# Will this change to a Trainium2 kernel pass its check?

The kernel runs 3 model parts in a row (tinystar, lstm, stablelm) on the 8 cores of one Trainium2 chip. It is written with Tile and Bass and kept as a source tree under src/, which a build step joins into one file. The check builds it, runs it in the instruction-level simulator with the race detector on, and compares the outputs with a reference. The source before the change passes.

## The change

~~~diff
--- a/src/common/stream.py
+++ b/src/common/stream.py
@@ -1,11 +1,28 @@
+import math
 from src.common.order import SYNC
 RING, DEPTH = 3, 3
 class Stream:
     def __init__(self, env):
-        self.env, self.count, self.gate = env, 0, None
+        self.env, self.count, self.gate, self.queue = env, 0, None, []
         self.ring = [[env.tc.alloc_semaphore(f"stream{i}_{j}") for j in range(DEPTH)] for i in range(RING)]
     def hold(self, inst):
         self.gate = inst
+    def later(self, loads):
+        self.queue.append(loads)
+    def pump(self, megabytes, after=None):
+        if after is not None:
+            self.hold(after)
+        while self.queue and megabytes > 0:
+            load = next(self.queue[0], None)
+            if load is None:
+                self.queue.pop(0)
+                continue
+            megabytes -= sum(math.prod(part.shape) for part, _, _ in load[1]) * 2e-6
+            self.issue([load])
+    def need(self, tiles, count):
+        while len(tiles) < count:
+            assert self.queue, "a load is missing from the queue"
+            self.pump(0.1)
     def issue(self, loads):
         for tile, parts in loads:
             pieces = [piece for part in parts for piece in cut(*part)]
--- a/src/lstm/layer.py
+++ b/src/lstm/layer.py
@@ -1,7 +1,7 @@
 from src.common.types import BF16, P
 from src.lstm import config as c
 from src.lstm.load import Weights, first_state
-from src.lstm.output import Slices, WholeBlock
+from src.lstm.output import Slices
 from src.lstm.step import Gates, advance
 class Lstm:
     def __init__(self, env, ins):
@@ -41,8 +41,6 @@
     def finish(self, i, gates):
         state = advance(self.env, gates, self.cell)
         self.env.exchange.gather(self.trail[:, :, i * c.SEQS : (i + 1) * c.SEQS], state[:])
-    def whole(self, j, banks):
-        return WholeBlock(self.env, self.w, j, banks)
     def slice_loads(self):
         self.slices = Slices(self.env, self.w)
         return self.slices.loads(self.ins, self.x)
--- a/src/lstm/load.py
+++ b/src/lstm/load.py
@@ -17,16 +17,11 @@
             out=self.pick[:], in_=self.pick[:], pattern=[[-1, 4], [0, c.PAIR]], compare_op=ALU.is_equal,
             fill=0.0, base=0, channel_multiplier=1,
         )
-        self.rows = arena.tile("l.rows", [1, c.HIDDEN], BF16)
-        nc.gpsimd.dma_start(out=self.rows[:], in_=self.ins["lstm_b_o"].rearrange("(n p) -> n p", n=1))
     def gate_loads(self):
         self.w_back = self.env.arena.tile("l.wback", [P, c.KB, 4, P], BF16)
         self.w_in = self.env.arena.tile("l.win", [P, c.KB, 4, P], BF16)
         for t, name in ((self.w_back, "lstm_w_back"), (self.w_in, "lstm_w_in")):
             yield t, [(t[:, :, i, :], blocks(self.ins[name][:, self.gate_cols(gate)]), 1) for i, gate in enumerate(c.GATES)]
-    def out_loads(self):
-        self.w_o = self.env.arena.tile("l.wo", [P, c.KB, c.HIDDEN], BF16)
-        yield self.w_o, [(self.w_o[:], blocks(self.ins["lstm_w_o"]), 8)]
 def first_state(env, ins):
     nc, arena, eye = env.nc, env.arena, env.consts.ident[0 : c.SEQS, 0 : c.SEQS]
     raw = arena.tile("l.h0raw", [c.SEQS, c.HIDDEN], BF16)
--- a/src/lstm/output.py
+++ b/src/lstm/output.py
@@ -1,36 +1,14 @@
 from src.common.stream import blocks
 from src.common.types import BF16, F32, P
 from src.lstm import config as c
-def add_x(env, out, x, j, k, source=None):
+def add_x(env, out, x, j):
     for n in range(2):
         half, slot = divmod(c.SKIP + 2 * j + n, c.SLOTS)
-        src = source[:, half, slot, :] if source is not None else x[half][:, slot, k % c.X_BLOCKS, :]
         rows = slice(n * c.CHUNK, (n + 1) * c.CHUNK)
-        env.nc.tensor.matmul(out[rows], lhsT=src, rhs=env.consts.ident[:], start=False, stop=True, skip_group_check=True)
-class WholeBlock:
-    def __init__(self, env, w, j, banks):
-        self.env, self.w, self.j = env, w, j
-        self.acc = [env.arena.bank(b, [P, 512], F32, "rows") for b in banks]
-    def residual(self, x):
-        for half, acc in enumerate(self.acc):
-            cols = slice(half * 512, (half + 1) * 512)
-            self.env.nc.tensor.matmul(acc[:], lhsT=self.env.consts.ones[0:1, :], rhs=self.w.rows[0:1, cols], start=True, stop=True)
-            for k in range(4):
-                add_x(self.env, acc[:, k * P : (k + 1) * P], x, self.j, 4 * half + k)
-    def trail(self, half, blocks, trail):
-        cols = slice(half * 512, (half + 1) * 512)
-        for k in blocks:
-            rows = trail[:, k, self.j * P : (self.j + 1) * P]
-            self.env.nc.tensor.matmul(self.acc[half][:], lhsT=rows, rhs=self.w.w_o[:, k, cols], start=False, stop=True, skip_group_check=True)
-    def store(self, half, out):
-        cols = slice(half * 512, (half + 1) * 512)
-        if half:
-            self.env.nc.scalar.copy(out[:, cols], self.acc[half][:])
-        else:
-            self.env.nc.vector.tensor_copy(out[:, cols], self.acc[half][:])
+        env.nc.tensor.matmul(out[rows], lhsT=x[:, half, slot, :], rhs=env.consts.ident[:], start=False, stop=True, skip_group_check=True)
 class Slices:
     def __init__(self, env, w):
-        self.env, self.w = env, w
+        self.env, self.w, self.there = env, w, []
     def loads(self, ins, x):
         env, at = self.env, self.env.ds(self.env.pid * P, P)
         self.w_o = env.arena.tile("l.wos", [P, c.KB, P], BF16)
@@ -39,12 +17,14 @@
         yield self.row, [(self.row[:], ins["lstm_b_o"][at].rearrange("(n p) -> n p", n=1), 1)]
         self.x = env.arena.tile("l.slice", [P, 2, c.SLOTS, c.CHUNK], BF16)
         mine = [half[:, :, env.ds(env.pid % c.X_BLOCKS, 1), :].rearrange("p r one t -> p r (one t)") for half in x]
+        self.there.append(self.x)
         yield self.x, [(self.x[:, i], src, 1) for i, src in enumerate(mine)]
     def block(self, j, trail, bank):
         env, nc = self.env, self.env.nc
+        env.stream.need(self.there, 1)
         acc = env.arena.bank(bank, [P, P], F32, "slice")
         nc.tensor.matmul(acc[:], lhsT=env.consts.ones[0:1, :], rhs=self.row[:], start=True, stop=True)
-        add_x(env, acc[:], None, j, 0, source=self.x)
+        add_x(env, acc[:], self.x, j)
         for k in range(c.KB):
             rows = trail[:, k, j * P : (j + 1) * P]
             nc.tensor.matmul(acc[:], lhsT=rows, rhs=self.w_o[:, k, :], start=False, stop=True, skip_group_check=True)
--- a/src/lstm/plan.py
+++ b/src/lstm/plan.py
@@ -5,8 +5,6 @@
     return [
         Region("l.win", c.KB * 512 * 2, "t1.att", "values"),
         Region("l.wback", c.KB * 512 * 2, "t1.att", "values"),
-        Region("l.wo", c.KB * c.HIDDEN * 2, "t1.att", "early"),
-        Region("l.rows", c.HIDDEN * 2, "begin", "early"),
         Region("l.gates", 128 * 2, "begin", "values"),
         Region("l.pick", 4 * c.PAIR * 2, "begin", "values"),
         Region("l.h0raw", c.HIDDEN * 2, "begin", "begin"),
@@ -17,9 +15,10 @@
         Region("l.x0", x, "t1.up", "early"),
         Region("l.x1", x, "t1.up", "values"),
         Region("l.trail", c.KB * c.ROWS * 2, "t1.up", "end"),
-        Region("l.slice", 2 * c.SLOTS * c.CHUNK * 2, "early", "end"),
+        Region("l.slice", 2 * c.SLOTS * c.CHUNK * 2, "hand", "end"),
+        Region("l.mine", 128 * 2, "hand", "early"),
         Region("l.part", 5 * 128 * 2, "values", "end"),
-        Region("l.wos", c.KB * 128 * 2, "early", "end"),
+        Region("l.wos", c.KB * 128 * 2, "hand", "end"),
         Region("l.bos", 128 * 2, "begin", "end"),
     ]
 
--- a/src/lstm/step.py
+++ b/src/lstm/step.py
@@ -26,7 +26,7 @@
         cols = slice((i % 2) * c.SEQS, (i % 2 + 1) * c.SEQS)
         for g in range(4):
             for k in range(c.KB):
-                self.add(self.acc[g // 2][:, g % 2, cols], self.w.w_back[:, k, g, :], state(k))
+                self.last = self.add(self.acc[g // 2][:, g % 2, cols], self.w.w_back[:, k, g, :], state(k))
         return [acc[:, :, cols] for acc in self.acc]
 def advance(env, gates, cell):
     nc = env.nc
--- a/src/schedule.py
+++ b/src/schedule.py
@@ -1,4 +1,5 @@
 from contextlib import ExitStack
+from itertools import islice
 from src.common import consts
 from src.common.arena import Arena
 from src.common.env import Env
@@ -15,6 +16,7 @@
 from src.tinystar import plan as tinystar_plan
 from src.tinystar.layer import TinyStar
 STAGES = ["begin", "t0.att", "t0.up", "t0.down", "t1.att", "t1.up", "t1.down", "hand", "early", "qkv", "scores", "values", "end"]
+WINDOW = 1.1
 STATE = 5.9
 def regions():
     return consts.regions() + tinystar_plan.regions() + lstm_plan.regions() + stablelm_plan.regions()
@@ -43,14 +45,15 @@
     stable.begin()
     stream.issue(w[1].up_loads())
     tiny.mlp_up(0)
-    stream.issue(w[1].down_loads())
+    down = w[1].down_loads()
+    stream.issue(islice(down, 3))
     tiny.mlp_down(0)
     stream.hold(tiny.project(1))
+    stream.issue(down)
     stream.issue(lstm.w.gate_loads())
-    stream.issue(lstm.w.out_loads())
     stream.issue(stable.keys.loads("t1.att"))
     tiny.attend(1)
-    env.exchange.open(lstm.shared() + stable.shared() + homes, 15)
+    env.exchange.open(lstm.shared() + stable.shared() + homes, 16)
     stream.issue(stable.keys.loads("t1.up"))
     tiny.mlp_up(1)
     stream.issue(stable.keys.loads("t1.down"))
@@ -59,32 +62,27 @@
     nc, rows = env.nc, tiny.result()
     weave = Weave(env, 7)
     part = env.arena.tile("l.part", [P, 5, P], BF16)
-    def store_x(x):
-        nc.scalar.dma_start(out=outs[1][0:P, :], in_=x[:, 0:1024])
     def recurrence():
         lstm.open_pair(0)
         gates = lstm.recur(0)
         nc.scalar.preload_act_table_set("exp_and_others")
         yield 3.0
         yield Wait(6.5)
-        env.stream.hold(lstm.drive(steps=1, first=0))
-        for loads in (stable.keys.loads("hand"), stable.w.qkv_loads(), lstm.slice_loads()):
-            env.stream.issue(loads)
+        here = lstm.drive(steps=1, first=0)
+        env.stream.pump(WINDOW, after=here)
         lstm.finish(0, gates)
         yield 2.5
         lstm.drive(steps=1, first=1)
         yield 2.5
         yield Wait(3.4)
         for i in range(1, lstm_config.STEPS):
-            lstm.finish(i, lstm.recur(i))
+            gates = lstm.recur(i)
+            env.stream.pump(WINDOW if i + 1 < lstm_config.STEPS else 1e9, after=lstm.gates.last)
+            lstm.finish(i, gates)
             yield 1.8
             wait = STATE
             if i == 1:
-                nc.scalar.dma_start(out=y0[:, 0, :], in_=rows[:])
-                env.exchange.to_first(y0, rows[:])
-                block = lstm.whole(0, (4, 5))
-                block.residual(lstm.x)
-                weave.add(1, stablelm(block), STATE)
+                weave.add(1, stablelm(), STATE)
             if i == 6:
                 weave.add(2, others(), STATE + 1.5)
             if i % 2 and i + 1 < lstm_config.STEPS:
@@ -94,23 +92,34 @@
                 wait -= 3.2
             yield Wait(wait)
         yield from row_slices(env, lstm, part, y1, range(5, 6))
-    def stablelm(block):
-        yield from stable.start(block, store_x, lstm.trail)
+    def stablelm():
+        mine = env.arena.tile("l.mine", [P, P], BF16)
+        nc.vector.tensor_copy(mine[:], lstm.slice_block(0, 4)[:])
+        env.exchange.gather(stable.x[:].rearrange("b (r n) -> b r n", r=8), mine[:])
+        yield 1.0
+        yield Wait(5.5)
+        nc.scalar.dma_start(out=outs[1][0:P, :], in_=stable.x[:])
+        yield from stable.start()
         for _ in keys:
             pass
         yield from stable.attention()
         yield from stable.finish(outs[2])
     def others():
+        nc.scalar.dma_start(out=y0[:, 0, :], in_=rows[:])
+        env.exchange.to_first(y0, rows[:])
         yield from row_slices(env, lstm, part, y1, range(1, 5))
         store_tokens(env, y0, outs[0])
         store_rows(env, y1, outs[1], 1, 5)
     with by_hand(env.tc):
         lstm.take(rows)
         stable.open()
+        for loads in (stable.keys.loads("hand"), stable.w.qkv_loads(), lstm.slice_loads(), stable.value_loads("hand")):
+            env.stream.later(loads)
         keys = stable.keys.turn()
         weave.add(0, recurrence())
         weave.add(3, keys)
         weave.run()
+        env.stream.pump(1e9)
         store_rows(env, y1, outs[1], 5, 6)
 def row_slices(env, lstm, part, home, blocks):
     for j in blocks:
--- a/src/stablelm/config.py
+++ b/src/stablelm/config.py
@@ -9,6 +9,6 @@
 RES = 4
 PIECES = 16
 PER = SEQS // PIECES
-KEYS_BY = (("t1.att", 3), ("t1.up", 7), ("t1.down", 12), ("hand", 16))
-VALUES_BY = (("qkv", 3), ("scores", 14), ("values", 16))
+KEYS_BY = (("t1.att", 6), ("t1.up", 9), ("t1.down", 12), ("hand", 16))
+VALUES_BY = (("hand", 4), ("scores", 14), ("values", 16))
 
--- a/src/stablelm/layer.py
+++ b/src/stablelm/layer.py
@@ -10,35 +10,28 @@
         self.keys, self.values = Keys(env, ins["stablelm_k_past"]), []
     def shared(self):
         self.all = self.env.arena.tile("s.all", [P, 8, 2, c.SEQS], BF16)
-        return [self.all[:], self.ys]
+        self.x = self.env.arena.tile("s.x", [P, c.HALF], BF16)
+        return [self.all[:], self.ys, self.x[:]]
     def begin(self):
         self.w.biases()
     def open(self):
         self.qz = self.env.arena.tile("s.qz", [P, c.HEADS, 2, c.SEQS], BF16)
         self.env.nc.gpsimd.memset(self.qz[:], 0.0)
-    def start(self, block, store_x, trail):
-        env, nc, w = self.env, self.env.nc, self.w
-        x = env.arena.tile("s.x", [P, c.WIDTH], BF16)
-        for half in range(2):
-            for k in range(0, 8, 4):
-                block.trail(half, range(k, k + 4), trail)
-                yield 1.1
-            block.store(half, x)
-        store_x(x)
-        env.stream.issue(self.value_loads("qkv"))
-        nc.gpsimd.tensor_copy(x[:, c.HALF :], x[:, 0 : c.HALF])
+    def start(self):
+        env, nc, w, x = self.env, self.env.nc, self.w, self.x
         self.res = env.arena.tile("s.res", [P, c.SHARD], BF16)
-        nc.scalar.dma_start(out=self.res[:], in_=x[:, env.ds(env.pid * c.SHARD, c.SHARD)])
+        nc.scalar.dma_start(out=self.res[:], in_=x[:, env.ds(env.pid % 4 * c.SHARD, c.SHARD)])
         hat = qkv.norm_rows(env, x)
         yield Wait(5.0)
         h = qkv.norm_turned(env, w, hat)
         yield 0.5
         yield Wait(2.4)
+        env.stream.need(w.qkv, 4)
         qk, self.val = yield from qkv.project(env, w, h)
         qkv.rotate(env, w, qk)
         dup = qkv.double_queries(env, qk)
         self.snew = qkv.new_scores(env, qk)
-        env.stream.issue(self.value_loads("scores"))
+        env.stream.later(self.value_loads("scores"))
         yield Wait(2.4)
         qkv.turn_queries(env, dup, self.qz)
         yield 0.4
@@ -48,8 +41,8 @@
         sc = yield from attend.scores(env, self.qz, self.keys.pieces)
         pz = env.arena.tile("s.pz", [P, 2, c.HEADS, 2, c.SEQS], BF16)
         nc.gpsimd.memset(pz[:], 0.0)
-        env.stream.issue(self.value_loads("values"))
-        env.stream.issue(w.out_loads())
+        env.stream.later(self.value_loads("values"))
+        env.stream.later(w.out_loads())
         yield Wait(0.8)
         s = attend.turn_scores(env, sc)
         yield 1.1
@@ -59,15 +52,17 @@
         half = attend.new_values(env, pnew, self.val)
         yield 1.6
         yield Wait(1.4)
+        env.stream.need(self.values, c.PIECES)
         accs = yield from attend.products(env, self.values, pz)
         mix = attend.combine(env, accs, half)
         env.exchange.gather(self.all[:].rearrange("p r k b -> p r (k b)"), mix[:].rearrange("p k b -> p (k b)"))
         yield Wait(7.5)
     def finish(self, out):
         env, nc = self.env, self.env.nc
+        env.stream.need(self.w.o, 1)
         acc = env.arena.bank(5, [P, c.SHARD], F32, "y")
         for k in range(c.KB):
-            nc.tensor.matmul(acc[:], lhsT=self.all[:, k // 2, k % 2, :], rhs=self.w.o[:, k, :], start=k == 0, stop=k == c.KB - 1)
+            nc.tensor.matmul(acc[:], lhsT=self.all[:, k // 2, k % 2, :], rhs=self.w.o[0][:, k, :], start=k == 0, stop=k == c.KB - 1)
         y = env.arena.tile("s.y", [P, c.SHARD], BF16)
         nc.vector.tensor_add(y[:], acc[:], self.res[:])
         yield 2.5
--- a/src/stablelm/load.py
+++ b/src/stablelm/load.py
@@ -3,7 +3,7 @@
 from src.stablelm import config as c
 class Weights:
     def __init__(self, env, ins):
-        self.env, self.ins = env, ins
+        self.env, self.ins, self.qkv, self.o = env, ins, [], []
     def biases(self):
         nc, arena, ins = self.env.nc, self.env.arena, self.ins
         self.rows = arena.tile("s.rows", [1, 3, c.SHARD], BF16)
@@ -24,11 +24,15 @@
         self.turn = arena.tile("s.turn", [P, 2, c.TURN], F32)
         nc.vector.tensor_copy(self.turn[:], spread[:])
     def qkv_loads(self):
-        self.qkv = self.env.arena.tile("s.wqkv", [P, c.KB, 3, c.SHARD], BF16)
-        yield self.qkv, [(self.qkv[:, :, i, :], blocks(self.ins[f"stablelm_w_{n}"]), 4) for i, n in enumerate("qkv")]
+        for q in range(4):
+            t = self.env.arena.tile(f"s.wqkv{q}", [P, c.KB // 4, 3, c.SHARD], BF16)
+            rows = slice(q * c.WIDTH // 4, (q + 1) * c.WIDTH // 4)
+            self.qkv.append(t)
+            yield t, [(t[:, :, i, :], blocks(self.ins[f"stablelm_w_{n}"][rows]), 1) for i, n in enumerate("qkv")]
     def out_loads(self):
-        self.o = self.env.arena.tile("s.wo", [P, c.KB, c.SHARD], BF16)
-        yield self.o, [(self.o[:], blocks(self.ins["stablelm_w_o"]), 4)]
+        t = self.env.arena.tile("s.wo", [P, c.KB, c.SHARD], BF16)
+        self.o.append(t)
+        yield t, [(t[:], blocks(self.ins["stablelm_w_o"]), 4)]
 def cache_piece(env, past, name, i):
     tile = env.arena.tile(name, [P, c.PER, 256], BF16)
     rows = past[i * c.PER : (i + 1) * c.PER].rearrange("b h s e -> b (h s e)").rearrange("b (p f) -> p b f", p=P)
@@ -46,6 +50,7 @@
     def turn(self):
         env, nc, turns = self.env, self.env.nc, 0
         for i in range(c.PIECES):
+            env.stream.need(self.pieces, i + 1)
             for n in range(0, c.PER, 4):
                 turned = env.arena.bank(self.BANKS[turns % 2], [P, 4, 256], BF16, "kt")
                 part = self.pieces[i][:, n : n + 4, :]
--- a/src/stablelm/plan.py
+++ b/src/stablelm/plan.py
@@ -3,13 +3,12 @@
 def regions():
     piece = c.PER * 256 * 2
     out = [
-        Region("s.wqkv", c.KB * 3 * c.SHARD * 2, "hand", "qkv"),
         Region("s.wo", c.KB * c.SHARD * 2, "values", "end"),
         Region("s.rows", 3 * c.SHARD * 2, "begin", "qkv"),
         Region("s.stack", 128 * 2, "begin", "begin"),
         Region("s.cols", 32 * 4, "begin", "qkv"),
         Region("s.turn", 2 * c.TURN * 4, "begin", "qkv"),
-        Region("s.x", c.WIDTH * 2, "early", "end"),
+        Region("s.x", c.HALF * 2, "t1.up", "end"),
         Region("s.hat", c.HALF * 2, "qkv", "qkv"),
         Region("s.h", c.KB * c.SEQS * 2, "qkv", "qkv"),
         Region("s.qk", 2 * c.SHARD * 4, "qkv", "qkv"),
@@ -31,6 +30,7 @@
         Region("s.y", c.SHARD * 2, "values", "end"),
         Region("s.res", c.SHARD * 2, "qkv", "end"),
     ]
+    out += [Region(f"s.wqkv{q}", c.KB // 4 * 3 * c.SHARD * 2, "hand", "qkv") for q in range(4)]
     since = lambda table, i: next(stage for stage, n in table if i < n)
     out += [Region(f"s.k{i}", piece, since(c.KEYS_BY, i), "scores") for i in range(c.PIECES)]
     out += [Region(f"s.v{i}", piece, since(c.VALUES_BY, i), "values") for i in range(c.PIECES)]
--- a/src/stablelm/qkv.py
+++ b/src/stablelm/qkv.py
@@ -25,7 +25,7 @@
         acc = arena.bank(bank, [P, n, c.SHARD], F32, "qkv")
         nc.tensor.matmul(acc[:], lhsT=env.consts.ones[0:1, :], rhs=w.rows[:, part, :], start=True, stop=False)
         for k in range(c.KB):
-            nc.tensor.matmul(acc[:], lhsT=h[:, k, :], rhs=w.qkv[:, k, part, :], start=False, stop=k == c.KB - 1)
+            nc.tensor.matmul(acc[:], lhsT=h[:, k, :], rhs=w.qkv[k // 4][:, k % 4, part, :], start=False, stop=k == c.KB - 1)
             if k % 4 == 3:
                 yield 0.55 * n
         flat = acc[:].rearrange("b i n -> b (i n)")
--- a/src/tinystar/plan.py
+++ b/src/tinystar/plan.py
@@ -23,7 +23,7 @@
         Region("t.cols1", 128 * 4, "begin", "t1.down"),
         Region("t.stack0", 128 * 2, "begin", "begin"),
         Region("t.stack1", 128 * 2, "begin", "begin"),
-        Region("t.out", c.WIDTH * 2, "hand", "early"),
+        Region("t.out", c.WIDTH * 2, "hand", "end"),
     ]
     out += [Region(f"t.p{i}", 1024, "begin", "t1.att") for i in range(6)]
     att = [("begin", "t0.att"), ("begin", "t1.att")]
~~~

## Review

The change queues loads in Stream and shifts regions between stages. What does src/schedule.py look like before the change, and in what order do the stages run?

~~~text
$ cat -n src/schedule.py | sed -n '1,80p'
1	from contextlib import ExitStack
2	from src.common import consts
3	from src.common.arena import Arena
4	from src.common.env import Env
5	from src.common.exchange import Exchange
6	from src.common.order import by_hand
7	from src.common.stream import Stream
8	from src.common.types import BF16, P
9	from src.common.weave import Wait, Weave
10	from src.lstm import config as lstm_config
11	from src.lstm import plan as lstm_plan
12	from src.lstm.layer import Lstm
13	from src.stablelm import plan as stablelm_plan
14	from src.stablelm.layer import StableLm
15	from src.tinystar import plan as tinystar_plan
16	from src.tinystar.layer import TinyStar
17	STAGES = ["begin", "t0.att", "t0.up", "t0.down", "t1.att", "t1.up", "t1.down", "hand", "early", "qkv", "scores", "values", "end"]
18	STATE = 5.9
19	def regions():
20	    return consts.regions() + tinystar_plan.regions() + lstm_plan.regions() + stablelm_plan.regions()
21	def run(tc, ins, outs):
22	    with ExitStack() as stack:
23	        env = Env(tc, stack, Arena(tc, stack, regions(), STAGES))
24	        env.consts = consts.Consts(env.arena)
25	        env.stream = Stream(env)
26	        tiny, lstm, stable = TinyStar(env, ins), Lstm(env, ins), StableLm(env, ins)
27	        y0 = tc.nc.dram_tensor("y0_rows", [P, 8, 768], BF16)[:, :, :]
28	        y1 = tc.nc.dram_tensor("y1_parts", [P, 8, 5 * P], BF16)[:, :, :]
29	        env.exchange = Exchange(env)
30	        env.exchange.open(tiny.shared(), 2)
31	        tokens(env, tiny, lstm, stable, ins, [y0, y1])
32	        steps(env, tiny, lstm, stable, y0, y1, outs)
33	        env.exchange.close()
34	def tokens(env, tiny, lstm, stable, ins, homes):
35	    w, stream = tiny.w, env.stream
36	    tiny.begin(ins)
37	    stream.issue(w[0].query_loads())
38	    stream.hold(tiny.project(0))
39	    for loads in (w[0].out_loads, w[0].up_loads, w[0].down_loads, w[1].query_loads, w[1].out_loads):
40	        stream.issue(loads())
41	    tiny.attend(0)
42	    lstm.begin()
43	    stable.begin()
44	    stream.issue(w[1].up_loads())
45	    tiny.mlp_up(0)
46	    stream.issue(w[1].down_loads())
47	    tiny.mlp_down(0)
48	    stream.hold(tiny.project(1))
49	    stream.issue(lstm.w.gate_loads())
50	    stream.issue(lstm.w.out_loads())
51	    stream.issue(stable.keys.loads("t1.att"))
52	    tiny.attend(1)
53	    env.exchange.open(lstm.shared() + stable.shared() + homes, 15)
54	    stream.issue(stable.keys.loads("t1.up"))
55	    tiny.mlp_up(1)
56	    stream.issue(stable.keys.loads("t1.down"))
57	    tiny.mlp_down(1)
58	def steps(env, tiny, lstm, stable, y0, y1, outs):
59	    nc, rows = env.nc, tiny.result()
60	    weave = Weave(env, 7)
61	    part = env.arena.tile("l.part", [P, 5, P], BF16)
62	    def store_x(x):
63	        nc.scalar.dma_start(out=outs[1][0:P, :], in_=x[:, 0:1024])
64	    def recurrence():
65	        lstm.open_pair(0)
66	        gates = lstm.recur(0)
67	        nc.scalar.preload_act_table_set("exp_and_others")
68	        yield 3.0
69	        yield Wait(6.5)
70	        env.stream.hold(lstm.drive(steps=1, first=0))
71	        for loads in (stable.keys.loads("hand"), stable.w.qkv_loads(), lstm.slice_loads()):
72	            env.stream.issue(loads)
73	        lstm.finish(0, gates)
74	        yield 2.5
75	        lstm.drive(steps=1, first=1)
76	        yield 2.5
77	        yield Wait(3.4)
78	        for i in range(1, lstm_config.STEPS):
79	            lstm.finish(i, lstm.recur(i))
80	            yield 1.8
~~~

The change adds a queue, pump and need to Stream in src/common/stream.py. How does issue pick semaphores, rings and the gate, and on which engine do the loads stand?

~~~text
$ cat -n src/common/stream.py | sed -n '1,60p'
1	from src.common.order import SYNC
2	RING, DEPTH = 3, 3
3	class Stream:
4	    def __init__(self, env):
5	        self.env, self.count, self.gate = env, 0, None
6	        self.ring = [[env.tc.alloc_semaphore(f"stream{i}_{j}") for j in range(DEPTH)] for i in range(RING)]
7	    def hold(self, inst):
8	        self.gate = inst
9	    def issue(self, loads):
10	        for tile, parts in loads:
11	            pieces = [piece for part in parts for piece in cut(*part)]
12	            sems = self.ring[self.count % RING][: len(pieces)]
13	            self.count += 1
14	            done = {(sem, 16 * len(pieces[i::DEPTH])): [tile] for i, sem in enumerate(sems)}
15	            with self.env.tc.tile_critical(done=done):
16	                if self.gate is not None:
17	                    self.env.tc.add_manual_dep(self.env.tc.active_crit_inst, self.gate.ins.name, SYNC, reason="stream hold")
18	                    self.gate = None
19	                for n, (out, source) in enumerate(pieces):
20	                    if n >= DEPTH:
21	                        self.env.nc.sync.wait_ge(sems[n % DEPTH], 16 * (n // DEPTH))
22	                    self.env.nc.sync.dma_start(out=out, in_=source).then_inc(sems[n % DEPTH], 16)
23	def cut(part, source, cuts):
24	    size = part.shape[1] // cuts
25	    return [(part[:, i * size : (i + 1) * size], source[:, i * size : (i + 1) * size]) for i in range(cuts)]
26	def blocks(source):
27	    return source.rearrange("(k p) n -> p k n", p=128)
~~~

Stream.issue takes ring count % 3, up to three semaphores, and puts loads on nc.sync under tile_critical with a done table; the gate is attached once. What does the rest of steps do, and where does slice_block or store_rows stand?

~~~text
$ cat -n src/schedule.py | sed -n '78,150p'
78	        for i in range(1, lstm_config.STEPS):
79	            lstm.finish(i, lstm.recur(i))
80	            yield 1.8
81	            wait = STATE
82	            if i == 1:
83	                nc.scalar.dma_start(out=y0[:, 0, :], in_=rows[:])
84	                env.exchange.to_first(y0, rows[:])
85	                block = lstm.whole(0, (4, 5))
86	                block.residual(lstm.x)
87	                weave.add(1, stablelm(block), STATE)
88	            if i == 6:
89	                weave.add(2, others(), STATE + 1.5)
90	            if i % 2 and i + 1 < lstm_config.STEPS:
91	                lstm.open_pair((i + 1) // 2)
92	                lstm.drive()
93	                yield 3.2
94	                wait -= 3.2
95	            yield Wait(wait)
96	        yield from row_slices(env, lstm, part, y1, range(5, 6))
97	    def stablelm(block):
98	        yield from stable.start(block, store_x, lstm.trail)
99	        for _ in keys:
100	            pass
101	        yield from stable.attention()
102	        yield from stable.finish(outs[2])
103	    def others():
104	        yield from row_slices(env, lstm, part, y1, range(1, 5))
105	        store_tokens(env, y0, outs[0])
106	        store_rows(env, y1, outs[1], 1, 5)
107	    with by_hand(env.tc):
108	        lstm.take(rows)
109	        stable.open()
110	        keys = stable.keys.turn()
111	        weave.add(0, recurrence())
112	        weave.add(3, keys)
113	        weave.run()
114	        store_rows(env, y1, outs[1], 5, 6)
115	def row_slices(env, lstm, part, home, blocks):
116	    for j in blocks:
117	        env.nc.scalar.copy(part[:, j - 1, :], lstm.slice_block(j, 4 + j % 2)[:])
118	        yield 1.2
119	    cols = slice((blocks[0] - 1) * P, blocks[-1] * P)
120	    mine = part[:].rearrange("p j n -> p (j n)")[:, cols]
121	    env.nc.scalar.dma_start(out=home[:, 0, cols], in_=mine)
122	    env.exchange.to_first(home[:, :, cols], mine)
123	def store_rows(env, y1, out, first, last):
124	    rows = out[first * P : last * P, :].rearrange("(j p) (r n) -> p r j n", p=P, r=8)
125	    env.exchange.store(rows, y1[:, :, (first - 1) * P : (last - 1) * P].rearrange("p r (j n) -> p r j n", n=P))
126	def store_tokens(env, y0, out):
127	    for half in range(2):
128	        rows = out[512 * half : 512 * half + 512, :].rearrange("(r t) f -> t r f", t=64)
129	        env.exchange.store(rows, y0[64 * half : 64 * half + 64])
~~~

Stream does not show how regions become addresses. How does src/common/arena.py place regions by stage, and what does it do when a tile is requested earlier or later than its stage?

~~~text
$ cat -n src/common/arena.py | sed -n '1,80p'
1	import random
2	from dataclasses import dataclass
3	from src.common.types import BANK_BYTES
4	SBUF_BYTES = 186 * 1024
5	ALIGN = 64
6	TRIES = 20000
7	@dataclass(frozen=True)
8	class Region:
9	    name: str
10	    bytes: int
11	    first: str
12	    last: str
13	def first_fit(order):
14	    placed, where = [], {}
15	    for name, size, first, last in order:
16	        offset = 0
17	        for lo, hi in sorted((o, o + s) for o, s, b, e in placed if b <= last and first <= e):
18	            if offset + size <= lo:
19	                break
20	            offset = max(offset, hi)
21	        placed.append((offset, size, first, last))
22	        where[name] = offset
23	    return where, max(o + s for o, s, _, _ in placed)
24	def layout(regions, stages, limit):
25	    at = {s: n for n, s in enumerate(stages)}
26	    order = [(r.name, -(-r.bytes // ALIGN) * ALIGN, at[r.first], at[r.last]) for r in regions]
27	    assert len({r[0] for r in order}) == len(order), "arena: a region is listed twice"
28	    order.sort(key=lambda r: (-r[3], r[2], -r[1]))
29	    where, high = first_fit(order)
30	    rand = random.Random(0)
31	    for _ in range(TRIES):
32	        if high <= limit:
33	            return where
34	        other = order[:]
35	        other.insert(rand.randrange(len(other)), other.pop(rand.randrange(len(other))))
36	        there, top = first_fit(other)
37	        if top <= high:
38	            order, where, high = other, there, top
39	    raise ValueError(f"arena: the plan needs {high} bytes, {limit} are there")
40	class Arena:
41	    def __init__(self, tc, stack, regions, stages):
42	        self.tc, self.nc = tc, tc.nc
43	        self.regions = {r.name: r for r in regions}
44	        self.where = layout(regions, stages, SBUF_BYTES)
45	        self.sbuf = stack.enter_context(tc.sbuf_pool(name="arena", bufs=1))
46	        self.psum = stack.enter_context(tc.psum_pool(name="banks", bufs=1))
47	    def tile(self, name, shape, dtype):
48	        size = dtype_bytes(dtype)
49	        for n in shape[1:]:
50	            size *= n
51	        assert size <= self.regions[name].bytes, f"{name}: {size} bytes asked, {self.regions[name].bytes} planned"
52	        return self.sbuf.tile(list(shape), dtype, name=name.replace(".", "_"), tag=name, offset=self.where[name])
53	    def bank(self, first, shape, dtype, name="acc"):
54	        return self.psum.tile(list(shape), dtype, name=f"{name}_b{first}", tag=f"bank{first}", offset=first * BANK_BYTES)
55	def dtype_bytes(dtype):
56	    return {"bfloat16": 2, "float32": 4, "int32": 4, "uint32": 4}[str(dtype).split(".")[-1]]
~~~

The lines so far do not show the exchange. How does src/common/exchange.py count its gathers, and what does the second argument of open, raised from 15 to 16, govern?

~~~text
$ cat -n src/common/exchange.py | sed -n '1,80p'
1	from contextlib import ExitStack
2	from concourse import mybir
3	from concourse.replica_groups import get_cc_xor_peer_info
4	from src.common.types import CORES
5	ARMS = 128
6	class Exchange:
7	    def __init__(self, env):
8	        self.env, self.tc, self.phase = env, env.tc, ExitStack()
9	    def open(self, outs, sems):
10	        self.close()
11	        self.cc = self.phase.enter_context(self.tc.collective(replica_groups=[list(range(CORES))], shared_outs=outs, sems=sems))
12	        self.free = list(self.cc.sems)
13	    def close(self):
14	        self.phase.close()
15	    def gather(self, out, src, pattern="R p f -> S p R f"):
16	        sem = self.free.pop(0)
17	        inc = self.cc.remote_dma_broadcast_einops(out, src, remote_sem=sem, repeat=pattern)
18	        self.cc.wait_inc(sem, inc, acquire=[out])
19	    def store(self, out, src):
20	        self.env.nc.sync.dma_start(out=out, in_=src, cond=self.env.pid == 0)
21	    def to_first(self, out, src):
22	        sem = self.free.pop(0)
23	        for arm in self.tc.SwitchCoreId([mybir.EngineType.Pool], n=ARMS):
24	            rank = arm.logical % CORES
25	            if rank:
26	                peer = get_cc_xor_peer_info(arm.logical, rank)
27	                self.cc.remote_dma(
28	                    out[:, rank], src, remote_sem=sem, pid=peer.peer_pid, routing_id=peer.peer_routing_id,
29	                    dma_engine_mask=peer.peer_dma_mask,
30	                )
31	            else:
32	                masks = [get_cc_xor_peer_info(arm.logical + r, r).peer_dma_mask for r in range(1, CORES)]
33	                self.cc.wait_inc(sem, sum(m.bit_count() for m in masks), acquire=[out])
~~~

The arena places regions by first and last stage and asks the pool for fixed offsets; Exchange hands out semaphores by pop. The hazards are shared bytes among moved regions, a lost gate or slot wait, semaphore supply and sync queue order. What does src/stablelm/layer.py allocate, and when?

~~~text
$ cat -n src/stablelm/layer.py | sed -n '1,80p'
1	from src.common.types import BF16, F32, P
2	from src.common.weave import Wait
3	from src.stablelm import config as c
4	from src.stablelm import attend, qkv
5	from src.stablelm.load import Keys, Weights, cache_piece
6	class StableLm:
7	    def __init__(self, env, ins):
8	        self.env, self.ins, self.w = env, ins, Weights(env, ins)
9	        self.ys = env.nc.dram_tensor("ys", [P, 8, c.SHARD], BF16)[:, :, :]
10	        self.keys, self.values = Keys(env, ins["stablelm_k_past"]), []
11	    def shared(self):
12	        self.all = self.env.arena.tile("s.all", [P, 8, 2, c.SEQS], BF16)
13	        return [self.all[:], self.ys]
14	    def begin(self):
15	        self.w.biases()
16	    def open(self):
17	        self.qz = self.env.arena.tile("s.qz", [P, c.HEADS, 2, c.SEQS], BF16)
18	        self.env.nc.gpsimd.memset(self.qz[:], 0.0)
19	    def start(self, block, store_x, trail):
20	        env, nc, w = self.env, self.env.nc, self.w
21	        x = env.arena.tile("s.x", [P, c.WIDTH], BF16)
22	        for half in range(2):
23	            for k in range(0, 8, 4):
24	                block.trail(half, range(k, k + 4), trail)
25	                yield 1.1
26	            block.store(half, x)
27	        store_x(x)
28	        env.stream.issue(self.value_loads("qkv"))
29	        nc.gpsimd.tensor_copy(x[:, c.HALF :], x[:, 0 : c.HALF])
30	        self.res = env.arena.tile("s.res", [P, c.SHARD], BF16)
31	        nc.scalar.dma_start(out=self.res[:], in_=x[:, env.ds(env.pid * c.SHARD, c.SHARD)])
32	        hat = qkv.norm_rows(env, x)
33	        yield Wait(5.0)
34	        h = qkv.norm_turned(env, w, hat)
35	        yield 0.5
36	        yield Wait(2.4)
37	        qk, self.val = yield from qkv.project(env, w, h)
38	        qkv.rotate(env, w, qk)
39	        dup = qkv.double_queries(env, qk)
40	        self.snew = qkv.new_scores(env, qk)
41	        env.stream.issue(self.value_loads("scores"))
42	        yield Wait(2.4)
43	        qkv.turn_queries(env, dup, self.qz)
44	        yield 0.4
45	        yield Wait(0.7)
46	    def attention(self):
47	        env, nc, w = self.env, self.env.nc, self.w
48	        sc = yield from attend.scores(env, self.qz, self.keys.pieces)
49	        pz = env.arena.tile("s.pz", [P, 2, c.HEADS, 2, c.SEQS], BF16)
50	        nc.gpsimd.memset(pz[:], 0.0)
51	        env.stream.issue(self.value_loads("values"))
52	        env.stream.issue(w.out_loads())
53	        yield Wait(0.8)
54	        s = attend.turn_scores(env, sc)
55	        yield 1.1
56	        p, pnew = attend.softmax(env, s, self.snew)
57	        yield Wait(5.0)
58	        attend.turn_weights(env, p, pz)
59	        half = attend.new_values(env, pnew, self.val)
60	        yield 1.6
61	        yield Wait(1.4)
62	        accs = yield from attend.products(env, self.values, pz)
63	        mix = attend.combine(env, accs, half)
64	        env.exchange.gather(self.all[:].rearrange("p r k b -> p r (k b)"), mix[:].rearrange("p k b -> p (k b)"))
65	        yield Wait(7.5)
66	    def finish(self, out):
67	        env, nc = self.env, self.env.nc
68	        acc = env.arena.bank(5, [P, c.SHARD], F32, "y")
69	        for k in range(c.KB):
70	            nc.tensor.matmul(acc[:], lhsT=self.all[:, k // 2, k % 2, :], rhs=self.w.o[:, k, :], start=k == 0, stop=k == c.KB - 1)
71	        y = env.arena.tile("s.y", [P, c.SHARD], BF16)
72	        nc.vector.tensor_add(y[:], acc[:], self.res[:])
73	        yield 2.5
74	        nc.scalar.dma_start(out=self.ys[:, 0, :], in_=y[:])
75	        env.exchange.to_first(self.ys, y[:])
76	        env.exchange.store(out, self.ys.rearrange("b r n -> b (r n)"))
77	    def value_loads(self, stage):
78	        while len(self.values) < dict(c.VALUES_BY)[stage]:
79	            i = len(self.values)
80	            load = cache_piece(self.env, self.ins["stablelm_v_past"], f"s.v{i}", i)
~~~

The arena does not check stages against the run, so it would not report a plan that departs from program order. The exchange opens a collective with a given number of semaphores, and each gather and each to_first takes one of them. How do the recurrence, drive, finish and shared in src/lstm/layer.py work, and what does take do?

~~~text
$ cat -n src/lstm/layer.py | sed -n '1,60p'
1	from src.common.types import BF16, P
2	from src.lstm import config as c
3	from src.lstm.load import Weights, first_state
4	from src.lstm.output import Slices, WholeBlock
5	from src.lstm.step import Gates, advance
6	class Lstm:
7	    def __init__(self, env, ins):
8	        self.env, self.ins, self.w = env, ins, Weights(env, ins)
9	    def shared(self):
10	        arena = self.env.arena
11	        self.x = [arena.tile(f"l.x{i}", [P, c.SLOTS, c.X_BLOCKS, c.CHUNK], BF16) for i in range(2)]
12	        self.trail = arena.tile("l.trail", [P, c.KB, c.ROWS], BF16)
13	        return [x[:] for x in self.x] + [self.trail[:]]
14	    def begin(self):
15	        self.w.biases()
16	        self.state0, self.cell = first_state(self.env, self.ins)
17	    def take(self, rows):
18	        env, nc = self.env, self.env.nc
19	        own = env.arena.tile("l.xown", [P, 2, c.X_BLOCKS, c.CHUNK], BF16)
20	        for i in range(2):
21	            part = slice(i * c.CHUNK, (i + 1) * c.CHUNK)
22	            turned = env.arena.bank(6 + i, [P, c.X_BLOCKS, c.CHUNK], BF16, "turned")
23	            for k in range(c.X_BLOCKS):
24	                nc.tensor.transpose(turned[:, k, :], rows[part, k * P : (k + 1) * P], env.consts.ident[part, part])
25	            if i:
26	                nc.scalar.copy(own[:, i], turned[:])
27	            else:
28	                nc.vector.tensor_copy(own[:, i], turned[:])
29	        for i in range(2):
30	            env.exchange.gather(self.x[i][:].rearrange("p r k t -> p r (k t)"), own[:, i].rearrange("p k t -> p (k t)"))
31	    def state(self, i):
32	        if not i:
33	            return lambda k: self.state0[:, k, :]
34	        return lambda k: self.trail[:, k, (i - 1) * c.SEQS : i * c.SEQS]
35	    def open_pair(self, m):
36	        self.gates = Gates(self.env, self.w, m)
37	    def drive(self, **which):
38	        return self.gates.drive(self.x, **which)
39	    def recur(self, i):
40	        return self.gates.recur(i, self.state(i))
41	    def finish(self, i, gates):
42	        state = advance(self.env, gates, self.cell)
43	        self.env.exchange.gather(self.trail[:, :, i * c.SEQS : (i + 1) * c.SEQS], state[:])
44	    def whole(self, j, banks):
45	        return WholeBlock(self.env, self.w, j, banks)
46	    def slice_loads(self):
47	        self.slices = Slices(self.env, self.w)
48	        return self.slices.loads(self.ins, self.x)
49	    def slice_block(self, j, bank):
50	        return self.slices.block(j, self.trail, bank)
~~~

The weave's choice of thread decides when pump and need fire relative to each other. Which rule does src/common/weave.py follow for Wait values and priorities?

~~~text
$ grep -rnE . src/common/weave.py
1:from dataclasses import dataclass
2:from src.common.order import keep_warm
3:WARM_US, WARM_MOST = 0.3, 12
4:@dataclass(frozen=True)
5:class Wait:
6:    us: float
7:@dataclass
8:class Lane:
9:    chain: object
10:    rank: int
11:    ready: float
12:class Weave:
13:    def __init__(self, env, warm_bank):
14:        self.env, self.warm_bank, self.now, self.lanes = env, warm_bank, 0.0, []
15:    def add(self, rank, chain, after=0.0):
16:        self.lanes.append(Lane(chain, rank, self.now + after))
17:        self.lanes.sort(key=lambda lane: lane.rank)
18:    def run(self):
19:        while self.lanes:
20:            lane = next((lane for lane in self.lanes if lane.ready <= self.now + 1e-6), None)
21:            if lane is None:
22:                self.idle(min(lane.ready for lane in self.lanes))
23:                continue
24:            cost = next(lane.chain, None)
25:            if cost is None:
26:                self.lanes.remove(lane)
27:            elif isinstance(cost, Wait):
28:                lane.ready = self.now + cost.us
29:            else:
30:                self.now += cost
31:                lane.ready = self.now
32:    def idle(self, until):
33:        count = int((until - self.now) / WARM_US) - 1
34:        if count > 0:
35:            keep_warm(self.env, self.warm_bank, min(count, WARM_MOST))
36:        self.now = until
~~~

The lstm constants have not been printed. Which do src/lstm, in particular plan, config, load and step, declare?

~~~text
$ grep -rnE 'Region\(|^[A-Z].* = |arena.tile|arena.bank' src/lstm
src/lstm/step.py:3:BANKS = ((0, 1), (2, 3))
src/lstm/step.py:7:        self.acc = [env.arena.bank(b, [P, 2, c.PAIR], F32, "gates") for b in BANKS[pair % 2]]
src/lstm/config.py:2:STEPS, SEQS, HIDDEN = 8, 96, 1024
src/lstm/config.py:3:ROWS = STEPS * SEQS
src/lstm/config.py:4:PAIR = 2 * SEQS
src/lstm/config.py:5:KB = HIDDEN // P
src/lstm/config.py:6:X_BLOCKS = 6
src/lstm/config.py:7:CHUNK, SLOTS = 64, 8
src/lstm/config.py:8:SKIP = 4
src/lstm/config.py:9:GATES = (0, 1, 3, 2)
src/lstm/config.py:10:ROW_BLOCKS = ROWS // P
src/lstm/output.py:13:        self.acc = [env.arena.bank(b, [P, 512], F32, "rows") for b in banks]
src/lstm/output.py:36:        self.w_o = env.arena.tile("l.wos", [P, c.KB, P], BF16)
src/lstm/output.py:38:        self.row = env.arena.tile("l.bos", [1, P], BF16)
src/lstm/output.py:40:        self.x = env.arena.tile("l.slice", [P, 2, c.SLOTS, c.CHUNK], BF16)
src/lstm/output.py:45:        acc = env.arena.bank(bank, [P, P], F32, "slice")
src/lstm/layer.py:11:        self.x = [arena.tile(f"l.x{i}", [P, c.SLOTS, c.X_BLOCKS, c.CHUNK], BF16) for i in range(2)]
src/lstm/layer.py:12:        self.trail = arena.tile("l.trail", [P, c.KB, c.ROWS], BF16)
src/lstm/layer.py:19:        own = env.arena.tile("l.xown", [P, 2, c.X_BLOCKS, c.CHUNK], BF16)
src/lstm/layer.py:22:            turned = env.arena.bank(6 + i, [P, c.X_BLOCKS, c.CHUNK], BF16, "turned")
src/lstm/plan.py:6:        Region("l.win", c.KB * 512 * 2, "t1.att", "values"),
src/lstm/plan.py:7:        Region("l.wback", c.KB * 512 * 2, "t1.att", "values"),
src/lstm/plan.py:8:        Region("l.wo", c.KB * c.HIDDEN * 2, "t1.att", "early"),
src/lstm/plan.py:9:        Region("l.rows", c.HIDDEN * 2, "begin", "early"),
src/lstm/plan.py:10:        Region("l.gates", 128 * 2, "begin", "values"),
src/lstm/plan.py:11:        Region("l.pick", 4 * c.PAIR * 2, "begin", "values"),
src/lstm/plan.py:12:        Region("l.h0raw", c.HIDDEN * 2, "begin", "begin"),
src/lstm/plan.py:13:        Region("l.h0", c.KB * c.SEQS * 2, "begin", "early"),
src/lstm/plan.py:14:        Region("l.c0raw", 128 * 2, "begin", "begin"),
src/lstm/plan.py:15:        Region("l.cell", c.SEQS * 4, "begin", "end"),
src/lstm/plan.py:16:        Region("l.xown", 2 * c.X_BLOCKS * c.CHUNK * 2, "hand", "hand"),
src/lstm/plan.py:17:        Region("l.x0", x, "t1.up", "early"),
src/lstm/plan.py:18:        Region("l.x1", x, "t1.up", "values"),
src/lstm/plan.py:19:        Region("l.trail", c.KB * c.ROWS * 2, "t1.up", "end"),
src/lstm/plan.py:20:        Region("l.slice", 2 * c.SLOTS * c.CHUNK * 2, "early", "end"),
src/lstm/plan.py:21:        Region("l.part", 5 * 128 * 2, "values", "end"),
src/lstm/plan.py:22:        Region("l.wos", c.KB * 128 * 2, "early", "end"),
src/lstm/plan.py:23:        Region("l.bos", 128 * 2, "begin", "end"),
src/lstm/load.py:11:        self.gates = arena.tile("l.gates", [4, P], BF16)
src/lstm/load.py:14:        self.pick = arena.tile("l.pick", [4, 4, c.PAIR], BF16)
(50 lines in all)
~~~

l.part is planned from values, but others writes it from lane 2, added at i == 6. How many yields do scores and products in src/stablelm/attend.py take, and which engine and bank do they use?

~~~text
$ cat -n src/stablelm/attend.py | sed -n '1,80p'
1	from src.common.types import ACT, ALU, AX, BF16, F32, P
2	from src.stablelm import config as c
3	RAW_BANKS = (4, 5, 6, 7)
4	PER_BANK = 32
5	def scores(env, qz, keys):
6	    nc, arena = env.nc, env.arena
7	    sc = arena.tile("s.sc", [P, 2, 2, c.SEQS], F32)
8	    columns = qz[:].rearrange("p h r b -> p (h r) b")
9	    for n, bank in enumerate(RAW_BANKS):
10	        raw = arena.bank(bank, [P, 2, 8, PER_BANK], F32, "raw")
11	        for i in range(PER_BANK):
12	            b = n * PER_BANK + i
13	            for blk in range(2):
14	                lhs = keys[b // c.PER][:, b % c.PER, blk * P : (blk + 1) * P]
15	                nc.tensor.matmul(raw[:, blk, :, i], lhsT=lhs, rhs=columns[:, :, b], start=True, stop=True)
16	            if i % 16 == 15:
17	                yield 1.0
18	        picked = raw[:].rearrange("p k (h r) b -> p h k r b", h=c.HEADS)
19	        seqs = slice(n * PER_BANK, (n + 1) * PER_BANK)
20	        for h in range(c.HEADS):
21	            rows = slice(32 * h, 32 * h + 32)
22	            if n % 2:
23	                nc.scalar.copy(sc[rows, :, :, seqs], picked[rows, h])
24	            else:
25	                nc.vector.tensor_copy(sc[rows, :, :, seqs], picked[rows, h])
26	    return sc
27	def turn_scores(env, sc):
28	    turned = env.arena.bank(4, [P, c.RES, P], F32, "sct")
29	    for r in range(c.RES):
30	        env.nc.tensor.transpose(turned[:, r, :], sc[:, r // 2, r % 2, :], env.consts.ident32[:])
31	    return turned
32	def softmax(env, s, snew):
33	    nc, arena = env.nc, env.arena
34	    by_head = s[:].rearrange("b r (h k) -> b h r k", h=c.HEADS)
35	    neg = env.small([P, c.HEADS], F32, "sneg")
36	    nc.vector.tensor_reduce(neg[:], by_head, axis=AX.XY, op=ALU.max, negate=True)
37	    low, gap, bias = (env.small([P, c.HEADS], F32, n) for n in ("slow", "sgap", "sbias"))
38	    nc.vector.tensor_scalar(low[:], snew[:], -1.0, None, ALU.mult)
39	    nc.vector.tensor_tensor(low[:], low[:], neg[:], op=ALU.min)
40	    nc.vector.tensor_scalar(bias[:], low[:], c.SCALE, None, ALU.mult)
41	    nc.vector.tensor_add(gap[:], snew[:], low[:])
42	    e = arena.tile("s.e", [P, c.RES, P], F32)
43	    sums, pnew = env.small([P, c.HEADS], F32, "ssum"), env.small([P, c.HEADS], F32, "pnew")
44	    ev = e[:].rearrange("b r (h k) -> b h r k", h=c.HEADS)
45	    for h in range(c.HEADS):
46	        nc.scalar.activation(ev[:, h], by_head[:, h], ACT.Exp, bias=bias[:, h : h + 1], scale=c.SCALE, accum_out=sums[:, h : h + 1])
47	    nc.scalar.activation(pnew[:], gap[:], ACT.Exp, scale=c.SCALE)
48	    nc.vector.tensor_add(sums[:], sums[:], pnew[:])
49	    nc.vector.reciprocal(sums[:], sums[:])
50	    nc.vector.tensor_mul(pnew[:], pnew[:], sums[:])
51	    p = arena.tile("s.p", [P, c.RES, P], BF16)
52	    pv = p[:].rearrange("b r (h k) -> b r h k", h=c.HEADS)
53	    inv = sums[:].unsqueeze(1).unsqueeze(3).broadcast_to([P, c.RES, c.HEADS, 32])
54	    nc.vector.tensor_tensor(pv, e[:].rearrange("b r (h k) -> b r h k", h=c.HEADS), inv, op=ALU.mult)
55	    return p, pnew
56	def turn_weights(env, p, pz):
57	    nc = env.nc
58	    for k in range(2):
59	        turned = env.arena.bank(5 - k, [P, 2, P], BF16, "pt")
60	        for r in range(2):
61	            nc.tensor.transpose(turned[:, r, :], p[:, 2 * k + r, :], env.consts.ident[:])
62	        for h in range(c.HEADS):
63	            rows = slice(32 * h, 32 * h + 32)
64	            if k:
65	                nc.scalar.copy(pz[rows, k, h], turned[rows])
66	            else:
67	                nc.vector.tensor_copy(pz[rows, k, h], turned[rows])
68	def products(env, vs, pz):
69	    nc, out = env.nc, []
70	    columns = pz[:].rearrange("p k h r b -> p k (h r) b")
71	    for n in range(2):
72	        acc = env.arena.bank(6 + n, [P, 8, 64], F32, "pv")
73	        for i in range(64):
74	            b = 64 * n + i
75	            for blk in range(2):
76	                v = vs[b // c.PER][:, b % c.PER, blk * P : (blk + 1) * P]
77	                nc.tensor.matmul(acc[:, :, i], lhsT=v, rhs=columns[:, blk, :, b], start=blk == 0, stop=blk == 1)
78	            if i % 16 == 15:
79	                yield 1.0
80	        out.append(acc)
~~~

Which regions of src/stablelm/plan.py stand beside l.part, l.mine and the value pieces, and until which stage?

~~~text
$ cat -n src/stablelm/plan.py | sed -n '1,45p'
1	from src.common.arena import Region
2	from src.stablelm import config as c
3	def regions():
4	    piece = c.PER * 256 * 2
5	    out = [
6	        Region("s.wqkv", c.KB * 3 * c.SHARD * 2, "hand", "qkv"),
7	        Region("s.wo", c.KB * c.SHARD * 2, "values", "end"),
8	        Region("s.rows", 3 * c.SHARD * 2, "begin", "qkv"),
9	        Region("s.stack", 128 * 2, "begin", "begin"),
10	        Region("s.cols", 32 * 4, "begin", "qkv"),
11	        Region("s.turn", 2 * c.TURN * 4, "begin", "qkv"),
12	        Region("s.x", c.WIDTH * 2, "early", "end"),
13	        Region("s.hat", c.HALF * 2, "qkv", "qkv"),
14	        Region("s.h", c.KB * c.SEQS * 2, "qkv", "qkv"),
15	        Region("s.qk", 2 * c.SHARD * 4, "qkv", "qkv"),
16	        Region("s.prod", c.SHARD * 4, "qkv", "qkv"),
17	        Region("s.by0", 2 * 128 * 4, "qkv", "qkv"),
18	        Region("s.by1", 2 * 128 * 4, "qkv", "qkv"),
19	        Region("s.val", c.SHARD * 4, "qkv", "values"),
20	        Region("s.qdup", 2 * c.SHARD * 2, "qkv", "qkv"),
21	        Region("s.qz", c.SEQS * 8 * 2, "hand", "scores"),
22	        Region("s.pz", c.SEQS * 16 * 2, "scores", "values"),
23	        Region("s.sc", c.RES * c.SEQS * 4, "scores", "scores"),
24	        Region("s.e", c.RES * c.SEQS * 4, "scores", "values"),
25	        Region("s.p", c.RES * c.SEQS * 2, "scores", "values"),
26	        Region("s.new", c.SHARD * 4, "values", "values"),
27	        Region("s.half", c.HEADS * c.SEQS * 4, "values", "values"),
28	        Region("s.odd", c.HEADS * c.SEQS * 4, "values", "values"),
29	        Region("s.mix", 2 * c.SEQS * 2, "values", "values"),
30	        Region("s.all", 16 * c.SEQS * 2, "t1.up", "end"),
31	        Region("s.y", c.SHARD * 2, "values", "end"),
32	        Region("s.res", c.SHARD * 2, "qkv", "end"),
33	    ]
34	    since = lambda table, i: next(stage for stage, n in table if i < n)
35	    out += [Region(f"s.k{i}", piece, since(c.KEYS_BY, i), "scores") for i in range(c.PIECES)]
36	    out += [Region(f"s.v{i}", piece, since(c.VALUES_BY, i), "values") for i in range(c.PIECES)]
37	    return out
~~~

Adding lane times from these yields puts row block 5 of lane 0 at about 74.0, with raw bank 7 of scores still uncopied, so l.part against s.sc is open. Does add in src/lstm/step.py return its matmul?

~~~text
$ cat -n src/lstm/step.py | sed -n '1,60p'
1	from src.common.types import ACT, ALU, BF16, F32, P
2	from src.lstm import config as c
3	BANKS = ((0, 1), (2, 3))
4	class Gates:
5	    def __init__(self, env, w, pair):
6	        self.env, self.w, self.pair = env, w, pair
7	        self.acc = [env.arena.bank(b, [P, 2, c.PAIR], F32, "gates") for b in BANKS[pair % 2]]
8	        for i, acc in enumerate(self.acc):
9	            env.nc.tensor.matmul(acc[:], lhsT=w.gates[:], rhs=w.pick[:, 2 * i : 2 * i + 2, :], start=True, stop=True)
10	    def add(self, out, lhs, rhs):
11	        return self.env.nc.tensor.matmul(out, lhsT=lhs, rhs=rhs, start=False, stop=True, skip_group_check=True)
12	    def drive(self, x, steps=2, first=0):
13	        if steps == 2:
14	            runs = [(x[h][:, slot : slot + n], slice(at * c.CHUNK, (at + n) * c.CHUNK)) for h, slot, n, at in c.runs(3 * self.pair, 3)]
15	        else:
16	            runs = []
17	            for at, n in ((0, 64), (64, 32)) if not first else ((96, 32), (128, 64)):
18	                (h, slot, _, _), off = c.runs(3 * self.pair + at // c.CHUNK, 1)[0], at % c.CHUNK
19	                runs.append((x[h][:, slot : slot + 1, :, off : off + n], slice(at, at + n)))
20	        for g in range(4):
21	            for k in range(c.KB):
22	                for src, cols in runs:
23	                    last = self.add(self.acc[g // 2][:, g % 2, cols], self.w.w_in[:, k, g, :], src[:, :, k % c.X_BLOCKS, :])
24	        return last
25	    def recur(self, i, state):
26	        cols = slice((i % 2) * c.SEQS, (i % 2 + 1) * c.SEQS)
27	        for g in range(4):
28	            for k in range(c.KB):
29	                self.add(self.acc[g // 2][:, g % 2, cols], self.w.w_back[:, k, g, :], state(k))
30	        return [acc[:, :, cols] for acc in self.acc]
31	def advance(env, gates, cell):
32	    nc = env.nc
33	    half = env.small([P, 2, c.SEQS], F32, "half", bufs=1)
34	    new, out, keep, add, twice, bent, gate = (env.small([P, c.SEQS], F32, n, bufs=1) for n in ("new", "out", "keep", "add", "twice", "bent", "gate"))
35	    nc.scalar.activation(half[:], gates[0], ACT.Tanh, scale=0.5)
36	    nc.vector.scalar_tensor_tensor(keep[:], half[:, 1, :], 1.0, cell[:], ALU.add, ALU.mult)
37	    nc.scalar.activation(new[:], gates[1][:, 1, :], ACT.Tanh)
38	    nc.scalar.activation(out[:], gates[1][:, 0, :], ACT.Tanh, scale=0.5)
39	    nc.vector.scalar_tensor_tensor(add[:], half[:, 0, :], 1.0, new[:], ALU.add, ALU.mult)
40	    nc.vector.tensor_add(twice[:], keep[:], add[:])
41	    nc.scalar.activation(bent[:], twice[:], ACT.Tanh, scale=0.5)
42	    nc.vector.tensor_scalar(gate[:], out[:], 0.5, 0.5, ALU.mult, ALU.add)
43	    state = env.small([P, c.SEQS], BF16, "state")
44	    nc.vector.tensor_mul(state[:], gate[:], bent[:])
45	    nc.vector.tensor_scalar(cell[:], twice[:], 0.5, None, ALU.mult)
46	    return state
~~~

Yes: add in step.py returns its matmul, line 11. l.part against s.sc rests on a placement that was not fully printed. Does the changed kernel pass the check?

## Verdict

1. The change makes loads lazy in Stream, splits s.wqkv, gathers block 0 into s.x and delays the StableLM lane.
2. Semaphores: the gathers and sends are 2 x, 8 trail, s.x, s.all, y0, two y1 and ys: 16, as opened.
3. Gates: add returns its matmul (step.py line 11), and need issues loads before the readers that follow. No cycle was found.
4. s.x starts at t1.up and is a shared out of the collective opened there. pid % 4 folds the residual.
5. Banks 4 and 5: lane 1 outranks lane 2. Lane 0's block 5 uses bank 5 at about 74.0, when scores has copied it and raw bank 7 is live.
6. The risk that weighs most: l.part is planned from values but written at 74.0, before s.sc has its last use. The random retries of layout were not followed, so this stays open, likely harmless.

Forecast: passes.

## The check

~~~text
tile_stack_tinystar_lstm_stablelm.py: 31 modules, 1467 lines
Relative error of output 0 in the simulator: 4.519e-03
Relative error of output 1 in the simulator: 4.793e-03
Relative error of output 2 in the simulator: 5.906e-03
1 passed
~~~

## What the pass rests on

The check passed with relative errors of 4.519e-03, 4.793e-03 and 5.906e-03, so no open hazard fired; the output does not show the placement or the semaphore bound. The y0 sends now read t.out after the qkv stage. What happens when its region again ends at early?

The change moves the copy and the sends of rows from step 1 of the recurrence into others, which starts after step 6. The region t.out therefore has to last beyond early. With its old end, layout may give its bytes to tiles of qkv or later, such as s.qk or s.by0. Their first write waits for the last use of t.out, while the copy to y0 on the ACT queue and, after it, the sends of to_first in a switch on Pool are issued later, behind instructions that need these tiles. Tile's scheduler should find a cycle.

~~~diff
--- a/src/tinystar/plan.py
+++ b/src/tinystar/plan.py
@@ -23,7 +23,7 @@
         Region("t.cols1", 128 * 4, "begin", "t1.down"),
         Region("t.stack0", 128 * 2, "begin", "begin"),
         Region("t.stack1", 128 * 2, "begin", "begin"),
-        Region("t.out", c.WIDTH * 2, "hand", "end"),
+        Region("t.out", c.WIDTH * 2, "hand", "early"),
     ]
     out += [Region(f"t.p{i}", 1024, "begin", "t1.att") for i in range(6)]
     att = [("begin", "t0.att"), ("begin", "t1.att")]
~~~

Likely a deadlock at the build: Tile's scheduler reports instructions or tile slots that wait for the release of t_out, with a tile of the qkv stage on the same bytes.

~~~text
tile_stack_tinystar_lstm_stablelm.py: 31 modules, 1467 lines
E   concourse.bass_interp.DeadlockException: Deadlock detected!
E   Tile s_v15_4164 (needed by I-4968, InstRemoteWaitInc from src/common/stream.py:32) is waiting for a slot of tag 's.v15' of pool 'arena' (bufs=1); live tiles on the bytes of that tag's free slots: s_k2_1413.
E   Tile s_wo_4452 (needed by I-4973, InstRemoteWaitInc from src/common/stream.py:32) is waiting for a slot of tag 's.wo' of pool 'arena' (bufs=1); live tiles on the bytes of that tag's free slots: s_k0_1403, s_k1_1408.
E   Tile s_v14_4159 (needed by I-4963, InstRemoteWaitInc from src/common/stream.py:32) is waiting for a slot of tag 's.v14' of pool 'arena' (bufs=1); live tiles on the bytes of that tag's free slots: s_k5_1428, s_k6_1701.
E   Tile s_v7_3374 (needed by I-4928, InstRemoteWaitInc from src/common/stream.py:32) is waiting for a slot of tag 's.v7' of pool 'arena' (bufs=1); live tiles on the bytes of that tag's free slots: s_wqkv2_2656.
E   Tile s_v11_3394 (needed by I-4948, InstRemoteWaitInc from src/common/stream.py:32) is waiting for a slot of tag 's.v11' of pool 'arena' (bufs=1); live tiles on the bytes of that tag's free slots: s_wqkv3_2687.
E   Tile s_v4_3359 (needed by I-4913, InstRemoteWaitInc from src/common/stream.py:32) is waiting for a slot of tag 's.v4' of pool 'arena' (bufs=1); live tiles on the bytes of that tag's free slots: s_wqkv0_2467, s_wqkv1_2647.
E   Tile s_v5_3364 (needed by I-4918, InstRemoteWaitInc from src/common/stream.py:32) is waiting for a slot of tag 's.v5' of pool 'arena' (bufs=1); live tiles on the bytes of that tag's free slots: s_wqkv1_2647.
E   Tile s_pz_3784 (needed by I-3785, InstMemset from src/stablelm/layer.py:43) is waiting for a slot of tag 's.pz' of pool 'arena' (bufs=1); live tiles on the bytes of that tag's free slots: s_wqkv0_2467.
E   Tile s_v8_3379 (needed by I-4933, InstRemoteWaitInc from src/common/stream.py:32) is waiting for a slot of tag 's.v8' of pool 'arena' (bufs=1); live tiles on the bytes of that tag's free slots: s_wqkv2_2656.
E   Tile s_h_3013 (needed by I-3032, InstActivation from src/common/norm.py:26) is waiting for a slot of tag 's.h' of pool 'arena' (bufs=1); live tiles on the bytes of that tag's free slots: t_out_2030.
E   Tile qkv_b4_3049 (needed by I-3050, InstMatmult from src/stablelm/qkv.py:26) is waiting for a slot of tag 'bank4' of pool 'banks' (bufs=1); all of that tag's slots are held by turned_b4_3014.
E   If the tiles on a line above must be live at the same time, raise bufs= for their tag or give some of them another tag.
E   If tiles on the same bytes must be live at the same time, give one of them other bytes, for example with offset= or a larger ring window.
Core 0 deadlocked waiting for tile slot s_v15_4164 (space=SB, bytes=524288, tag=Some("s.v15_arena_95")) in I-4968
Core 0 deadlocked waiting for tile slot s_wo_4452 (space=SB, bytes=1048576, tag=Some("s.wo_arena_95")) in I-4973
Core 0 deadlocked waiting for tile slot s_v14_4159 (space=SB, bytes=524288, tag=Some("s.v14_arena_95")) in I-4963
Core 0 deadlocked waiting for tile slot s_v7_3374 (space=SB, bytes=524288, tag=Some("s.v7_arena_95")) in I-4928
Core 0 deadlocked waiting for tile slot s_v11_3394 (space=SB, bytes=524288, tag=Some("s.v11_arena_95")) in I-4948
Core 0 deadlocked waiting for tile slot s_v4_3359 (space=SB, bytes=524288, tag=Some("s.v4_arena_95")) in I-4913
Core 0 deadlocked waiting for tile slot s_v5_3364 (space=SB, bytes=524288, tag=Some("s.v5_arena_95")) in I-4918
Core 0 deadlocked waiting for tile slot s_pz_3784 (space=SB, bytes=524288, tag=Some("s.pz_arena_95")) in I-3785
Core 0 deadlocked waiting for tile slot s_v8_3379 (space=SB, bytes=524288, tag=Some("s.v8_arena_95")) in I-4933
Core 0 deadlocked waiting for tile slot s_h_3013 (space=SB, bytes=524288, tag=Some("s.h_arena_95")) in I-3032
Core 0 deadlocked waiting for tile slot s_h_3013 (space=SB, bytes=524288, tag=Some("s.h_arena_95")) in I-3019
Core 0 deadlocked waiting for tile slot qkv_b4_3049 (space=PSUM, bytes=262144, tag=Some("bank4_banks_98")) in I-3050
(cores stuck: [0]; every core's waits and its program are in check.log)
1 failed
~~~

## Why

The change moves the y0 copy and the to_first sends of rows from step 1 of the recurrence into others, a lane added at step 6, and src/tinystar/plan.py lengthens t.out from early to end. So planned, the check passed. With only that end put back to early, Tile's scheduler reported a deadlock at the build: s_h, needed by an activation at src/common/norm.py line 26, waited for bytes on which t_out was live, while the y0 copy stands later on the same ACT queue. The runs isolate this region's end, not the stream queue, the sixteen exchange semaphores or the placement of l.part. To carry away: here, as in the source before the change, t.out held where its planned last stage covered its last readers, and failed where they had moved later but the region still ended at early.

Read before the verdict: src/schedule.py:1-80, src/common/stream.py:1-60, src/schedule.py:78-150, src/common/arena.py:1-80, src/common/exchange.py:1-80, src/stablelm/layer.py:1-80, src/lstm/layer.py:1-60, src/stablelm/attend.py:1-80, src/stablelm/plan.py:1-45, src/lstm/step.py:1-60.
